# Will this change to a Trainium2 kernel pass its check?

The kernel runs 3 model parts in a row (ast, owsm, falcon3) on the 8 cores of one Trainium2 chip. It is written with Tile and Bass and kept as a source tree under src/, which a build step joins into one file. The check builds it, runs it in the instruction-level simulator with the race detector on, and compares the outputs with a reference. The source before the change passes.

## The change

~~~diff
--- a/src/ast/config.py
+++ b/src/ast/config.py
@@ -1,7 +1,7 @@
 LAYERS, D, KT, FF = 2, 768, 6, 3072
 Q, HALF = 320, 40
 Q_TILES = ((0, 107), (107, 107), (214, 106))
-LOADS = [("a0down0", "a1up2"), ("a1down5", "oo0")]
+LOADS = [("a0down1", "a1up3"), ("in0", "merge2")]
 EXCHANGES = ["gather_a0", "scatter_a0", "gather_a1", "scatter_a1", "y0"]
 TURN_BANKS, OUT_BANKS, BACK_BANKS, UP_BANKS, BIAS_BANK, WARM_BANK = (4, 5), (0, 1), (4, 5), (2, 3, 6, 7), 7, 6
 WARM_NORM, WARM_GATHER, WARM_SCATTER, WARM_FEED = 10, (7, 10), 6, 5
--- a/src/ast/layer.py
+++ b/src/ast/layer.py
@@ -2,12 +2,12 @@
 from src.ast.config import LOADS
 def run(s, l, x, after, others):
     got = norm.attention(s, l, x, after)
-    s.stream.allow(LOADS[l][0], got)
+    s.stream.allow(LOADS[l][0], s.exchange.left(f"gather_a{l}"))
     others[0]()
     folded, biases = project.prepare(s, l)
     ready = project.keys_and_queries(s, l, got, folded, biases)
     arrived = attend.run(s, l, ready, project.relay(s, got))
-    s.stream.allow(LOADS[l][1], arrived)
+    s.stream.allow(LOADS[l][1], s.exchange.left(f"scatter_a{l}"))
     others[1]()
     out = output.run(s, l, arrived)
     return feed.run(s, l, out, others[2])
--- a/src/common/exchange.py
+++ b/src/common/exchange.py
@@ -14,6 +14,8 @@
         return self._send(name, out, in_, after, {"repeat": pattern})
     def scatter(self, name, out, in_, pattern, after):
         return self._send(name, out, in_, after, {"rearrange": pattern})
+    def left(self, name):
+        return self.sent[name], self.sent[name].n
     def settle(self):
         self.s.pool.wait(*[(e, e.n) for e in (*self.sent.values(), *self.got.values()) if e.n])
 
--- a/src/common/stream.py
+++ b/src/common/stream.py
@@ -1,6 +1,6 @@
 from src.common import arena
 from src.common.order import Loads
-LANES, SHORT = 3, 1024
+LANES, SHORT = 3, 2048
 class Piece:
     def __init__(self, name, shape, parts, late=False):
         self.name, self.shape, self.parts, self.late = name, shape, parts, late
--- a/src/owsm/config.py
+++ b/src/owsm/config.py
@@ -1,7 +1,7 @@
 D, KT, XT = 1024, 8, 6
 TAPS, MERGE_TAPS = 5, 3
 WIN, EDGE = 82, 3
-LOADS = ("mup2", "up2")
+LOADS = ("mdown0", "up3")
 EXCHANGES = ["gather_o", "edges", "scatter_o"]
 TURN_BANKS, UNIT_BANKS, GATE_BANKS, UNIT_TURN_BANKS, BIAS_BANK = (4, 5), (2, 3), (0, 1), (6, 7), 7
 CONV_BANKS, LOC_BANKS, ATT_BANKS, MERGE_BANKS = (0, 1), (2, 3), (4, 5), ((6, 7), (0, 1))
--- a/src/owsm/layer.py
+++ b/src/owsm/layer.py
@@ -2,7 +2,7 @@
 from src.owsm.config import LOADS
 def attention(s, after, clean, y0):
     got, hloc = norm.run(s, after)
-    s.stream.allow(LOADS[0], got)
+    s.stream.allow(LOADS[0], s.exchange.left("gather_o"))
     x_ready = norm.residual(s, after)
     folded, biases = project.prepare(s)
     cleared = project.clear(s)
@@ -16,7 +16,7 @@
     s.dve.wait(clean, s.toeplitz)
     extended = []
     arrived = attend.run(s, ready, relayed, {6: lambda: extended.append(edges.extend(s, edges_got))})
-    s.stream.allow(LOADS[1], arrived)
+    s.stream.allow(LOADS[1], s.exchange.left("scatter_o"))
     y0.arrive()
     return arrived, extended[0], x_ready
 def branches(s, arrived, extended, x_ready, taps):
--- a/src/owsm/positions.py
+++ b/src/owsm/positions.py
@@ -7,7 +7,7 @@
     loads = Loads(s.tc, "positions")
     for h in range(2):
         src = s.ins["owsm_pos_bias"][h:h + 1, :]
-        loads.start(s.nc.scalar.dma_start(out=s.a["hankel"][:, h, :], in_=bass.AP(tensor=src.tensor, offset=src.offset, ap=[[1, P], [1, WIDTH]])))
+        loads.start(s.nc.sync.dma_start(out=s.a["hankel"][:, h, :], in_=bass.AP(tensor=src.tensor, offset=src.offset, ap=[[1, P], [1, WIDTH]])))
     return loads
 def flip(s, loads):
     nc, a = s.nc, s.a
--- a/src/schedule.py
+++ b/src/schedule.py
@@ -40,16 +40,17 @@
         for i, c in enumerate(s.cols[1:]):
             c.turn(s.ident, ast_config.TURN_BANKS[i])
         clean.append(edges.clear(s))
+    def first():
+        setup.rest(s)
+        hankel.append(positions.load(s))
     def diagonals(l):
-        if l == 0:
-            hankel.append(positions.load(s))
         made.append(taps.build(s, l, ast_config.LAYERS))
     def bias():
         s.toeplitz = positions.flip(s, hankel[0])
     def nothing():
         pass
     for l in range(ast_config.LAYERS):
-        others = [bias if l else lambda: setup.rest(s), nothing if l else columns, lambda: diagonals(l)]
+        others = [bias if l else first, nothing if l else columns, lambda: diagonals(l)]
         marks = ast_layer.run(s, l, x, marks, others)
         x = s.a["x"][0:T, 0:768]
     return marks, made[-1], clean[0]
@@ -72,7 +73,7 @@
             mark = owsm_layer.branches(s, *marks, made)
         with section(s, "hidden", [y1.done()]):
             got = falcon_norm.send(s, mark)
-            s.stream.allow("fdown3", got)
+            s.stream.allow("fdown3", s.exchange.left("gather_f"))
             y1.send([got])
             res = down.residual(s, y1.rows, y1.got)
             hid = hidden.run(s, falcon_norm.gain(s, got))
~~~

## Review

The diff changes stream.allow marks, SHORT in src/common/stream.py from 1024 to 2048, and the piece names in LOADS. This look at src/common/stream.py, the file of the SHORT hunk, is to find out what allow does with a mark, what SHORT decides, and where pieces are placed.

~~~text
$ cat -n src/common/stream.py | sed -n '1,75p'
1	from src.common import arena
2	from src.common.order import Loads
3	LANES, SHORT = 3, 1024
4	class Piece:
5	    def __init__(self, name, shape, parts, late=False):
6	        self.name, self.shape, self.parts, self.late = name, shape, parts, late
7	        self.bytes = arena.size(shape, arena.BF)
8	def by_rows(name, src):
9	    k = src.shape[0] // 128
10	    return Piece(name, [128, k, src.shape[1]], [((slice(None), j), src[128 * j:128 * j + 128, :]) for j in range(k)])
11	class Stream:
12	    def __init__(self, tc, sp, pe, touch, pieces):
13	        self.nc, self.sp, self.pe, self.touch, self.pieces = tc.nc, sp, pe, touch, pieces
14	        self.lanes = [Loads(tc, f"lane{i}") for i in range(LANES)]
15	        self.index = {p.name: i for i, p in enumerate(pieces)}
16	        self.next, self.limit, self.gates, self.marks, self.used, self.tile, self.landed = 0, 0, {}, {}, [], {}, {}
17	        at, live = arena.RING, []
18	        for i, p in enumerate(pieces):
19	            if at + p.bytes > arena.END:
20	                at = arena.RING
21	            p.at, at = at, at + p.bytes
22	            p.need = max((j + 1 for j, q in live if q.at < p.at + p.bytes and p.at < q.at + q.bytes), default=0)
23	            live = [(j, q) for j, q in live if j >= p.need] + [(i, p)]
24	    def allow(self, last, *marks):
25	        self.gates[self.limit] = marks
26	        self.limit = self.index[last] + 1
27	        self.run()
28	    def run(self):
29	        while self.next < self.limit and self.pieces[self.next].need <= len(self.used):
30	            p, lane = self.pieces[self.next], self.lanes[self.next % LANES]
31	            self.sp.wait(lane.all(), *self.gates.pop(self.next, ()), *self.used[p.need - 1:p.need] if p.need else ())
32	            t = self.tile[p.name] = self.touch(self.nc.alloc_sbuf_tensor_at("w_" + p.name, p.shape, arena.BF, offset=p.at))
33	            for where, src in p.parts:
34	                lane.start(self.nc.sync.dma_start(out=t[where], in_=src, max_dma_last_dim=SHORT))
35	            self.landed[p.name] = lane.all()
36	            self.next += 1
37	    def get(self, name, *lines):
38	        for line in lines or (self.pe,):
39	            line.wait(self.landed[name])
40	        return self.touch(self.tile[name])
41	    def done(self, name, mark):
42	        last = self.index[name]
43	        for i in range(len(self.used), last + 1):
44	            if i == last or not self.pieces[i].late:
45	                self.marks.setdefault(i, mark)
46	        while len(self.used) in self.marks:
47	            self.used.append(max([self.marks[len(self.used)], *self.used[-1:]], key=lambda m: m[1]))
48	        self.run()
~~~

Lines 24-36 of src/common/stream.py store the marks under the old limit; the sync queue waits for them and for the lane before the piece's load. SHORT is max_dma_last_dim at line 34. Line 2 imports Loads from src/common/order.py: how does Loads count a start, and what does all() return?

~~~text
$ cat -n src/common/order.py | sed -n '1,75p'
1	class Line:
2	    def __init__(self, tc, eng, name):
3	        self.eng, self.sem, self.n, self.seen = eng, tc.alloc_semaphore(name), 0, {}
4	    def step(self, inst):
5	        inst.then_inc(self.sem, 1)
6	        self.n += 1
7	        return self, self.n
8	    def last(self):
9	        return self, self.n
10	    def wait(self, *marks):
11	        for by, n in marks:
12	            if n > self.seen.get(by, 0):
13	                self.eng.wait_ge(by.sem, n)
14	                self.seen[by] = n
15	class Loads:
16	    def __init__(self, tc, name):
17	        self.sem, self.n = tc.alloc_semaphore(name), 0
18	    def start(self, dma):
19	        dma.then_inc(self.sem, 16)
20	        self.n += 16
21	    def all(self):
22	        return self, self.n
23	class Arrival:
24	    def __init__(self, handle):
25	        self.handle, self.sem, self.n = handle, handle.sem, 0
26	    def add(self, n):
27	        self.n += n
28	        return self, self.n
29	class Credits:
30	    def __init__(self):
31	        self.users = {}
32	    def take(self, *lines, of):
33	        for name in of:
34	            marks = self.users.pop(name, ())
35	            for line in lines:
36	                line.wait(*marks)
37	    def give(self, name, *marks):
38	        self.users[name] = [*self.users.get(name, ()), *marks]
~~~

The lines read so far do not show what the exchange semaphores count; the answer on Loads stands in the order.py lines. The diff adds left() to src/common/exchange.py: what is sent[name], when does its n grow, and which engine issues the collective?

~~~text
$ cat -n src/common/exchange.py | sed -n '1,60p'
1	from src.common.order import Arrival
2	CORES = [list(range(8))]
3	class Exchange:
4	    def __init__(self, s, handle, names):
5	        self.s, self.cc = s, handle
6	        self.got = {n: Arrival(handle.sems[2 * i]) for i, n in enumerate(names)}
7	        self.sent = {n: Arrival(handle.sems[2 * i + 1]) for i, n in enumerate(names)}
8	    def _send(self, name, out, in_, after, how):
9	        nc, got, sent = self.s.nc, self.got[name], self.sent[name]
10	        self.s.pool.wait(*after)
11	        inc = self.cc.remote_dma_broadcast_einops(out, in_, remote_sem=got.handle, local_sem=sent.handle, **how)
12	        return got.add(inc), sent.add(nc.gpsimd.remote_dma_broadcast_local_sem_inc)
13	    def gather(self, name, out, in_, pattern, after):
14	        return self._send(name, out, in_, after, {"repeat": pattern})
15	    def scatter(self, name, out, in_, pattern, after):
16	        return self._send(name, out, in_, after, {"rearrange": pattern})
17	    def settle(self):
18	        self.s.pool.wait(*[(e, e.n) for e in (*self.sent.values(), *self.got.values()) if e.n])
~~~

Loads adds 16 per start and Arrival.n grows when _send queues the collective on pool, so left() needs the send queued before allow. The diff loads s.a["hankel"] earlier, and stream.py takes arena.RING and arena.END. Where do hankel and the ring lie, and what shares their bytes?

~~~text
$ cat -n src/common/arena.py | sed -n '1,75p'
1	from concourse import mybir
2	BF, F32 = mybir.dt.bfloat16, mybir.dt.float32
3	BASE, END = 16512, 229344
4	P, T, C = 128, 80, 8
5	def size(shape, dtype):
6	    n = 1
7	    for d in shape[1:]:
8	        n *= d
9	    return -(-n * (2 if dtype == BF else 4) // 32) * 32
10	def plan(entries, at):
11	    out = {}
12	    for name, shape, dtype in entries:
13	        out[name] = (at, shape, dtype)
14	        at += size(shape, dtype)
15	    return out, at
16	FIXED, AT = plan([
17	    ("ident", [P, P], BF), ("flip", [P, P], BF), ("cols", [P, 384], F32), ("cols16", [P, 32], BF), ("rows", [P, 1024], BF), ("qrows", [P, 640], BF),
18	    ("stats", [P, 64], F32), ("small", [P, 64], F32), ("roots", [P, 16], BF), ("rootb", [P, 2, 320], BF), ("biases", [P, 16], F32), ("x", [P, 1024], F32), ("y_bf", [P, 1024], BF),
19	    ("xhat", [P, 1024], BF), ("xmine", [P, 8 * T], BF), ("hmine", [P, 8, T], BF), ("yt", [P, 8, T], BF), ("hall", [P, C, 6 * T], BF), ("send", [P, 672], BF),
20	    ("recv", [P, C * 84], BF), ("vrow", [P, 192], BF), ("hidt", [P, 24, T], BF), ("spare", [P, 640], BF),
21	], BASE)
22	ATTEND, ATTEND_END = plan([
23	    ("hallk", [P, 6, C * T], BF), ("qt", [P, 2, 640], BF), ("kt", [P, 2, 640], BF), ("v", [P, 5, 192], BF), ("prob", [P, 3, 640], BF), ("probt", [P, 2, 5, P], BF),
24	], AT)
25	OWSM, OWSM_END = plan([
26	    ("hloc", [P, 8, T], BF), ("aext", [P, 8, 82], BF), ("uext", [P, 8, 86], BF), ("edge", [P, 2, 40], BF), ("edges", [P, 10, 2, 40], BF),
27	    ("valid", [P, 96], BF), ("pick", [P, 2, 96], BF), ("gated", [P, 8, 82], BF), ("pair", [P, 16, 82], BF), ("merged", [P, 16, T], BF),
28	    ("taps", [P, 40, P], BF), ("mtaps", [P, 48, P], BF),
29	], ATTEND_END)
30	OVER = [
31	    plan([("raw", [P, 2, P], F32)], FIXED["hidt"][0]), plan([("u32", [P, 1024], F32)], FIXED["hidt"][0]), plan([("biased", [P, 2, 640], F32)], FIXED["hidt"][0]),
32	    plan([("mixn", [P, 672], BF)], FIXED["send"][0]), plan([("toeplitz", [P, 2, 1152], BF)], OWSM["pair"][0]), plan([("hankel", [P, 2, 1152], BF)], OWSM["mtaps"][0] + 7680),
33	    plan([("stage", [P, 3, P], BF)], OWSM["gated"][0]),
34	    plan([("fall", [P, C, 8 * T], BF), ("fh", [P, 16, 96], BF), ("fsilu", [P, 2, 384], F32), ("fhid", [P, 8, 96], BF)], ATTEND["hallk"][0]),
35	    plan([("fpart", [P, 2048], BF), ("fgot", [P, C, 256], BF), ("fres", [P, 256], BF), ("ffin", [P, 256], BF), ("fout", [P, C, 256], BF)], OWSM["taps"][0]),
36	]
37	RING = OWSM_END
38	PLAN = FIXED | ATTEND | OWSM
39	for over, _ in OVER:
40	    PLAN = PLAN | over
41	assert FIXED["hidt"][0] + size([P, 1280], F32) <= AT and OVER[-2][1] <= ATTEND_END and OVER[-1][1] <= OWSM_END
42	class Arena:
43	    def __init__(self, tc):
44	        self.nc = tc.nc
45	        self.slab = self.nc.alloc_sbuf_tensor("arena", [P, (END - self.nc.sbuf_base) // 2 - 64], BF)
46	        self.psum = self.nc.alloc_psum_tensor("banks", [P, 8, 512], F32)
47	        self.t = {name: self.nc.alloc_sbuf_tensor_at(name, shape, dtype, offset=at) for name, (at, shape, dtype) in PLAN.items()}
48	        self.touched = {}
49	    def __getitem__(self, name):
50	        return self.touch(self.t[name])
51	    def touch(self, tensor):
52	        return self.touched.setdefault(tensor.name, tensor)
53	    def bank(self, b, width, n=1):
54	        return self.psum[:, b:b + n, 0:width] if n > 1 else self.psum[:, b, 0:width]
55	    def bank_bf(self, b, width):
56	        return self.psum[:, b, 0:width // 2].bitcast(BF)
~~~

The diff moves positions.load in src/schedule.py from diagonals(0) to first(), beside setup.rest. What order do the sections, stream pieces and allow marks have there?

~~~text
$ cat -n src/schedule.py | sed -n '1,80p'
1	from src.ast import config as ast_config
2	from src.ast import layer as ast_layer
3	from src.ast import plan as ast_plan
4	from src.common import setup
5	from src.common.arena import BF, T
6	from src.common.exchange import CORES, Exchange
7	from src.common.section import section
8	from src.common.state import State
9	from src.common.stream import Stream
10	from src.falcon3 import config as falcon_config
11	from src.falcon3 import down, hidden
12	from src.falcon3 import norm as falcon_norm
13	from src.falcon3 import plan as falcon_plan
14	from src.owsm import config as owsm_config
15	from src.owsm import edges
16	from src.owsm import layer as owsm_layer
17	from src.owsm import plan as owsm_plan
18	from src.owsm import positions
19	from src.owsm import taps
20	class Result:
21	    def __init__(self, s, name, width):
22	        self.s, self.name, self.width = s, name, width
23	        self.rows, self.home = s.nc.dram_tensor(name, [640, width], BF), s.tc.alloc_semaphore(name + "_home")
24	    def send(self, after):
25	        self.got, gone = self.s.exchange.gather(self.name, self.rows[:, :], self.s.a["y_bf"][0:T, 0:self.width], "R t d -> S (R t) d", after)
26	        self.s.free.give("y_bf", gone)
27	    def arrive(self):
28	        self.s.pool.wait(self.got)
29	        self.s.nc.gpsimd.drain().then_inc(self.home, 1)
30	    def done(self):
31	        return self.home, 1, [self.rows[:, :]]
32	    def store(self, out):
33	        for i in range(2):
34	            c = slice(self.width // 2 * i, self.width // 2 * (i + 1))
35	            self.s.nc.sync.dma_start(out=out[:, c], in_=self.rows[:, c])
36	def ast(s):
37	    marks, x = setup.begin(s), s.a["y_bf"][0:T, 0:768]
38	    clean, made, hankel = [], [], []
39	    def columns():
40	        for i, c in enumerate(s.cols[1:]):
41	            c.turn(s.ident, ast_config.TURN_BANKS[i])
42	        clean.append(edges.clear(s))
43	    def diagonals(l):
44	        if l == 0:
45	            hankel.append(positions.load(s))
46	        made.append(taps.build(s, l, ast_config.LAYERS))
47	    def bias():
48	        s.toeplitz = positions.flip(s, hankel[0])
49	    def nothing():
50	        pass
51	    for l in range(ast_config.LAYERS):
52	        others = [bias if l else lambda: setup.rest(s), nothing if l else columns, lambda: diagonals(l)]
53	        marks = ast_layer.run(s, l, x, marks, others)
54	        x = s.a["x"][0:T, 0:768]
55	    return marks, made[-1], clean[0]
56	def run(tc, ins, outs):
57	    s = State(tc, ins, outs)
58	    nc, a = s.nc, s.a
59	    y0, y1 = Result(s, "y0", 768), Result(s, "y1", 1024)
60	    names = ast_config.EXCHANGES + owsm_config.EXCHANGES + falcon_config.EXCHANGES
61	    shared = [a[n][:] for n in ("hall", "recv", "edges", "fall", "fgot", "fout")] + [y0.rows[:, :], y1.rows[:, :]]
62	    with nc.allow_low_precision("bf16 matmul operands"), tc.collective(replica_groups=CORES, shared_outs=shared, sems=2 * len(names)) as handle:
63	        s.exchange = Exchange(s, handle, names)
64	        pieces = ast_plan.pieces(ins) + owsm_plan.pieces(ins) + falcon_plan.pieces(ins)
65	        s.stream = Stream(tc, s.sp, s.pe, a.touch, pieces)
66	        with section(s, "ast"):
67	            mark, made, clean = ast(s)
68	        with section(s, "owsm", [y0.done()]):
69	            marks = owsm_layer.attention(s, mark, clean, y0)
70	        y0.store(outs[0])
71	        with section(s, "branches"):
72	            mark = owsm_layer.branches(s, *marks, made)
73	        with section(s, "hidden", [y1.done()]):
74	            got = falcon_norm.send(s, mark)
75	            s.stream.allow("fdown3", got)
76	            y1.send([got])
77	            res = down.residual(s, y1.rows, y1.got)
78	            hid = hidden.run(s, falcon_norm.gain(s, got))
79	            y1.arrive()
80	        y1.store(outs[1])
~~~

The diff changes positions.load, so this grep over src is to show each line that names hankel: who else writes or reads this tile, and what shares its bytes?

~~~text
$ grep -rnE 'hankel|positions\.|allow\(|toeplitz' src
src/schedule.py:38:    clean, made, hankel = [], [], []
src/schedule.py:45:            hankel.append(positions.load(s))
src/schedule.py:48:        s.toeplitz = positions.flip(s, hankel[0])
src/schedule.py:75:            s.stream.allow("fdown3", got)
src/common/arena.py:32:    plan([("mixn", [P, 672], BF)], FIXED["send"][0]), plan([("toeplitz", [P, 2, 1152], BF)], OWSM["pair"][0]), plan([("hankel", [P, 2, 1152], BF)], OWSM["mtaps"][0] + 7680),
src/common/stream.py:24:    def allow(self, last, *marks):
src/common/setup.py:12:    s.stream.allow("a0qkv")
src/owsm/layer.py:5:    s.stream.allow(LOADS[0], got)
src/owsm/layer.py:16:    s.dve.wait(clean, s.toeplitz)
src/owsm/layer.py:19:    s.stream.allow(LOADS[1], arrived)
src/owsm/attend.py:14:            bias, b = a["toeplitz"][:, h, 512 - 128 * i:1152 - 128 * i], MIX[(5 * h + i) % 2]
src/owsm/positions.py:10:        loads.start(s.nc.scalar.dma_start(out=s.a["hankel"][:, h, :], in_=bass.AP(tensor=src.tensor, offset=src.offset, ap=[[1, P], [1, WIDTH]])))
src/owsm/positions.py:18:        s.dve.wait(s.pe.step(nc.tensor.matmul(a.bank(b, PART), a["flip"][:], a["hankel"][:, h, at:at + PART], start=True, stop=True)))
src/owsm/positions.py:19:        mark = s.dve.step(nc.vector.tensor_copy(a["toeplitz"][:, h, at:at + PART], a.bank(b, PART)))
src/ast/layer.py:5:    s.stream.allow(LOADS[l][0], got)
src/ast/layer.py:10:    s.stream.allow(LOADS[l][1], arrived)
~~~

src/common/arena.py line 32 puts hankel at mtaps plus 7680; the five lines that name hankel outside the diagonals are now listed. src/common/stream.py line 15 indexes LOADS names by piece order, so this grep asks: in what order do the plans list pieces, and where are they got and done?

~~~text
$ grep -rnE 'by_rows\(|Piece\(|stream\.(get|done)\(|for . in range.*ins|EXCHANGES =|exchange\.(gather|scatter)\(|SHORT|mtaps' src
src/schedule.py:25:        self.got, gone = self.s.exchange.gather(self.name, self.rows[:, :], self.s.a["y_bf"][0:T, 0:self.width], "R t d -> S (R t) d", after)
src/common/arena.py:28:    ("taps", [P, 40, P], BF), ("mtaps", [P, 48, P], BF),
src/common/arena.py:32:    plan([("mixn", [P, 672], BF)], FIXED["send"][0]), plan([("toeplitz", [P, 2, 1152], BF)], OWSM["pair"][0]), plan([("hankel", [P, 2, 1152], BF)], OWSM["mtaps"][0] + 7680),
src/common/stream.py:3:LANES, SHORT = 3, 1024
src/common/stream.py:8:def by_rows(name, src):
src/common/stream.py:10:    return Piece(name, [128, k, src.shape[1]], [((slice(None), j), src[128 * j:128 * j + 128, :]) for j in range(k)])
src/common/stream.py:34:                lane.start(self.nc.sync.dma_start(out=t[where], in_=src, max_dma_last_dim=SHORT))
src/owsm/norm.py:19:    got, sent = s.exchange.gather("gather_o", a["hall"][:], a["xmine"][:, 0:XT * T], "R p f -> S p R f", copied)
src/owsm/config.py:5:EXCHANGES = ["gather_o", "edges", "scatter_o"]
src/owsm/output.py:10:    marks = hidden.add_banks(s, ATT_BANKS, 4, lambda k, m: s.stream.get(f"oo{k // 4}")[:, k % 4, 128 * m:128 * m + 128], [recv[:, k, :] for k in range(KT)], n=WIN)
src/owsm/output.py:11:    s.stream.done("oo1", marks[-1])
src/owsm/edges.py:19:    return s.exchange.gather("edges", a["edges"][:, 1:9], a["edge"][:], "R p s e -> S p R s e", [mark])[0]
src/owsm/mlp.py:32:    marks = hidden.add_banks(s, UP_BANKS, 4, lambda k, m: s.stream.get(f"mup{k // 2}")[:, k % 2, 128 * m:128 * m + 128], [a["hmine"][:, k, :] for k in range(KT)], ready)
src/owsm/mlp.py:33:    s.stream.done("mup3", marks[-1])
src/owsm/project.py:8:    nc, v, w = s.nc, s.dve, s.stream.get("oqkv", s.pe, s.dve)
src/owsm/project.py:26:    nc, a, pe, w = s.nc, s.a, s.pe, s.stream.get("oqkv")
src/owsm/project.py:59:        (b, j0, n), w = ((6, 0, 4), (7, 4, 1))[i], s.stream.get("oqkv")
src/owsm/project.py:72:            s.stream.done("oqkv", used)
src/owsm/unit.py:10:        return s.stream.get(f"in{k // 2}")[:, k % 2, at:at + n]
src/owsm/unit.py:23:    s.stream.done("in3", marks[-1])
src/owsm/merge.py:18:                    mm = nc.tensor.matmul(out, a["mtaps"][:, MERGE_TAPS * f + j, :], a["pair"][:, f, j:j + T], start=False, stop=j == MERGE_TAPS - 1)
src/owsm/merge.py:31:        w, rhs = s.stream.get(f"{weights}{k // 4}"), lhs[:, k, :]
src/owsm/merge.py:35:                s.stream.done(f"{weights}{k // 4}", s.pe.step(mm))
src/owsm/merge.py:39:    s.stream.done(f"{weights}{order[-1] // 4}", product.mark)
src/owsm/plan.py:6:    return [by_rows(f"{name}{i}", src[rows * i:rows * i + rows, :]) for i in order]
src/owsm/plan.py:9:    return ([Piece("oqkv", [128, 3, 8, 128], qkv, late=True)] + matrix(ins, "in", "in", 256, range(4)) + matrix(ins, "out", "out", 512, range(2))
src/owsm/plan.py:25:    return [([f"tap{j}" for j in range(TAPS)], ins["owsm_taps"][:, :].rearrange("j (k f) -> (j k) f", f=128))]
src/owsm/plan.py:27:    return [([f"mtap{j}" for j in range(MERGE_TAPS)], ins["owsm_merge_taps"][:, :].rearrange("j (k f) -> (j k) f", f=128))]
src/owsm/taps.py:4:PLACES = [("taps", "tap", TAPS, k, j) for k in range(8) for j in range(TAPS)] + [("mtaps", "mtap", MERGE_TAPS, k, j) for k in range(16) for j in range(MERGE_TAPS)]
src/owsm/ffn.py:10:        matmul.chain(nc, out, [(a["ident"][:], src[:, 1:81])] + [(a["mtaps"][:, 3 * k + j, :], src[:, j:j + T]) for j in range(3)])
src/owsm/attend.py:26:    return s.exchange.scatter("scatter_o", recv, windows, "R p s t -> s p R t", [s.dve.last()])[0]
src/owsm/local.py:22:    marks = hidden.add_banks(s, LOC_BANKS, 4, lambda k, m: s.stream.get(f"out{k // 4}")[:, k % 4, 128 * m:128 * m + 128], [a["gated"][:, k, :] for k in range(KT)], ready, WIN)
src/owsm/local.py:23:    s.stream.done("out1", marks[-1])
src/ast/norm.py:20:    got, sent = s.exchange.gather(f"gather_a{l}", a["hall"][:], a["xmine"][:, 0:KT * T], "R p f -> S p R f", marks)
src/ast/config.py:5:EXCHANGES = ["gather_a0", "scatter_a0", "gather_a1", "scatter_a1", "y0"]
src/ast/output.py:7:    wa, wb = s.stream.get(f"a{l}oA"), s.stream.get(f"a{l}oB")
src/ast/output.py:14:    s.stream.done(f"a{l}oB", product.mark)
src/ast/feed.py:18:        return s.stream.get(f"a{l}up{k}")[:, 128 * m:128 * m + 128]
src/ast/feed.py:20:    s.stream.done(f"a{l}up5", marks[-1])
src/ast/feed.py:30:        w, rhs = s.stream.get(f"a{l}down{k // 4}"), a["hidt"][:, k, :]
(63 lines in all)
~~~

The list cuts off at 40 of 63 lines, so the piece order is only partly shown; it names the PLACES list in src/owsm/taps.py line 4, which covers mtaps, where src/common/arena.py line 32 overlays hankel. Which slots does build write in each layer, and in what memory order around the hankel load?

~~~text
$ cat -n src/owsm/taps.py | sed -n '1,40p'
1	from concourse import mybir
2	from src.owsm.config import MERGE_TAPS, TAPS
3	ALU = mybir.AluOpType
4	PLACES = [("taps", "tap", TAPS, k, j) for k in range(8) for j in range(TAPS)] + [("mtaps", "mtap", MERGE_TAPS, k, j) for k in range(16) for j in range(MERGE_TAPS)]
5	def build(s, part, parts):
6	    n = len(PLACES)
7	    s.dve.wait(s.cols[1].ready, s.cols[2].ready)
8	    for tile, name, m, k, j in PLACES[n * part // parts:n * (part + 1) // parts]:
9	        mark = s.dve.step(s.nc.vector.tensor_scalar(s.a[tile][:, m * k + j, :], s.a["ident"][:], s.cols[1 if name == "tap" else 2].col(f"{name}{j}", k), None, ALU.mult))
10	    return mark
~~~

src/owsm/taps.py line 8 splits 88 places in two halves of 44, so layer 0 writes taps and the first 4 mtaps slots, 1024 bytes, below hankel's offset 7680. The piece order stays open from the cut-off list, which names src/owsm/plan.py: where do oqkv, in0, merge2, mdown0 and their neighbours stand, and which are late?

~~~text
$ cat -n src/owsm/plan.py | sed -n '1,28p'
1	from src.common.stream import Piece, by_rows
2	from src.owsm.config import MERGE_TAPS, TAPS
3	ALL = slice(None)
4	def matrix(ins, name, key, rows, order):
5	    src = ins["owsm_w_" + key]
6	    return [by_rows(f"{name}{i}", src[rows * i:rows * i + rows, :]) for i in order]
7	def pieces(ins):
8	    qkv = [((ALL, i), ins["owsm_w_" + n][:, :].rearrange("(k p) n -> p k n", p=128)) for i, n in enumerate("qkv")]
9	    return ([Piece("oqkv", [128, 3, 8, 128], qkv, late=True)] + matrix(ins, "in", "in", 256, range(4)) + matrix(ins, "out", "out", 512, range(2))
10	            + matrix(ins, "oo", "o", 512, range(2)) + matrix(ins, "merge", "merge", 512, (2, 3, 0, 1)) + matrix(ins, "mup", "mup", 256, range(4))
11	            + matrix(ins, "mdown", "mdown", 512, range(4)))
12	def rows(ins):
13	    out, r = [], 10
14	    for n in ("in", "mup", "o", "out", "merge", "mdown"):
15	        src = ins["owsm_b_" + n][:].rearrange("(r f) -> r f", f=1024)
16	        out.append((r, ["b_" + n], src.shape[0], src, 0))
17	        r += src.shape[0]
18	    return out
19	def projection_rows(ins):
20	    return [(2, ["b_" + n], 1, ins["owsm_b_" + n][:].rearrange("(r f) -> r f", r=1), 128 * i) for i, n in enumerate("qkv")]
21	def columns(ins):
22	    return [([n], ins["owsm_" + n][:].rearrange("(k f) -> k f", f=128)) for n in ("g_a", "b_a", "g_g", "b_g", "g_s", "b_s", "g_m", "b_m")]
23	BIAS16 = ("b_a", 8)
24	def taps(ins):
25	    return [([f"tap{j}" for j in range(TAPS)], ins["owsm_taps"][:, :].rearrange("j (k f) -> (j k) f", f=128))]
26	def merge_taps(ins):
27	    return [([f"mtap{j}" for j in range(MERGE_TAPS)], ins["owsm_merge_taps"][:, :].rearrange("j (k f) -> (j k) f", f=128))]
~~~

src/owsm/plan.py lines 9-11 list oqkv, in, out, oo, merge from merge2, mup, mdown in that order, with oqkv late: the steps from oo0 to merge2 and from mup2 to mdown0 move onward. The SHORT hunk is still open: how does lib/concourse use max_dma_last_dim, and must it divide the last dimension?

~~~text
$ grep -rnE 'max_dma_last_dim|max_last_dim|DMA_LAST_DIM|ap_last_dim' lib/concourse
(library or docs, not printed)
~~~

The grep did not show whether max_dma_last_dim must divide the last dimension; it pointed to lib/concourse/bass_core_rust.pyi line 749, where it is a parameter of balance_dma_aps. Do the stub lines around 749 state a rule for rows longer than the limit, or a refusal?

~~~text
$ cat -n lib/concourse/bass_core_rust.pyi | sed -n '722,780p'
(library or docs, not printed)
~~~

The stub lines did not state whether rows must divide by max_dma_last_dim; it stays open and is to be weighed. The diff also moves the hankel load to sync in src/owsm/positions.py: does load wait for anything before it starts, and does flip wait for both halves before reading hankel?

~~~text
$ cat -n src/owsm/positions.py | sed -n '1,26p'
1	import concourse.bass as bass
2	from src.common.arena import P
3	from src.common.order import Loads
4	from src.owsm.config import FLIP_BANKS
5	WIDTH, PART = 1152, 384
6	def load(s):
7	    loads = Loads(s.tc, "positions")
8	    for h in range(2):
9	        src = s.ins["owsm_pos_bias"][h:h + 1, :]
10	        loads.start(s.nc.scalar.dma_start(out=s.a["hankel"][:, h, :], in_=bass.AP(tensor=src.tensor, offset=src.offset, ap=[[1, P], [1, WIDTH]])))
11	    return loads
12	def flip(s, loads):
13	    nc, a = s.nc, s.a
14	    s.pe.wait(loads.all(), s.flip)
15	    for i in range(2 * WIDTH // PART):
16	        h, at, b = i // 3, PART * (i % 3), FLIP_BANKS[i % 2]
17	        s.free.take(s.pe, of=[b])
18	        s.dve.wait(s.pe.step(nc.tensor.matmul(a.bank(b, PART), a["flip"][:], a["hankel"][:, h, at:at + PART], start=True, stop=True)))
19	        mark = s.dve.step(nc.vector.tensor_copy(a["toeplitz"][:, h, at:at + PART], a.bank(b, PART)))
20	        s.free.give(b, mark)
21	    return mark
~~~

flip waits on pe for loads.all() and s.flip at src/owsm/positions.py line 14 before it reads hankel; load has no wait of its own. The hankel move closes on lines read; the row rule of max_dma_last_dim, src/ast/plan.py and src/common/setup.py stay unread. Does the changed kernel pass the check?

## Verdict

1. The change gates weight loads on sent counts, moves their limits, starts the hankel load earlier on sync, and sets SHORT to 2048.
2. Hankel memory: src/common/arena.py line 32 places it at mtaps plus 7680. src/owsm/taps.py line 8 gives layer 0 44 of 88 places, 40 taps and mtaps 0-3, ending at 1024 bytes. The tail belongs to layer 1, whose build is others[2], after bias in others[0]. src/owsm/positions.py lines 14 and 18 make pe wait for the load and dve for the reads.
3. Ring reuse: src/common/stream.py lines 22, 29 and 31 still demand the old piece's used mark, whatever the gate. The sent gate likely replaces arrival only as pacing. Whether each used mark covers its last reader was not read for every piece, so this stays partly open, likely safe.
4. Limits: src/owsm/plan.py lines 9-11 show merge2 and mdown0 moving onward. The order in src/ast/plan.py is unread; the numbered names likely move onward too.
5. Sync order: waits refer to marks already issued, and left() reads a count added at src/common/exchange.py line 12, so no cycle was found. setup.rest is unread.
6. Lane counts: src/common/order.py adds 16 per start, independent of SHORT.
7. The risk that weighs most is SHORT: no line read says whether 2048 must divide a row. It stays open, but a refusal seems unlikely.

Forecast: passes.

## The check

~~~text
tile_stack_ast_owsm_falcon3.py: 44 modules, 1472 lines
Relative error of output 0 in the simulator: 4.431e-03
Relative error of output 1 in the simulator: 5.514e-03
Relative error of output 2 in the simulator: 6.321e-03
1 passed
~~~

## What the pass rests on

The run passed with SHORT at 2048, so no row rule refused it. The arrival gates are gone, so the used wait at src/common/stream.py line 31 likely bears the ring reuse. src/ast/plan.py, unread so far, holds the first pieces: what sizes and order does it give?

~~~text
$ cat -n src/ast/plan.py | sed -n '1,40p'
1	from src.ast.config import D, FF, KT, LAYERS
2	from src.common.stream import Piece, by_rows
3	ALL = slice(None)
4	def pieces(ins):
5	    out = []
6	    for l in range(LAYERS):
7	        parts = [((ALL, ALL, slice(192 * i, 192 * i + 192)), ins["ast_w_" + n][l].rearrange("(k p) n -> p k n", p=128)) for i, n in enumerate("qkv")]
8	        out.append(Piece(f"a{l}qkv", [128, KT, 576], parts))
9	        wo = ins["ast_w_o"][l].rearrange("(g r) n -> r g n", g=4)
10	        out.append(Piece(f"a{l}oA", [128, 4, D], [((ALL, g), wo[0:128, g]) for g in range(4)]))
11	        out.append(Piece(f"a{l}oB", [128, 4, D], [((slice(64, 128), g), wo[128:192, g]) for g in range(4)]))
12	        out += [Piece(f"a{l}up{k}", [128, FF], [(ALL, ins["ast_w_up"][l, 128 * k:128 * k + 128, :])]) for k in range(KT)]
13	        out += [by_rows(f"a{l}down{i}", ins["ast_w_down"][l, 512 * i:512 * i + 512, :]) for i in range(6)]
14	    return out
15	def names(n):
16	    return [f"a{l}b_{n}" for l in range(LAYERS)]
17	def rows(ins):
18	    up = ins["ast_b_up"][:, :].rearrange("l (r f) -> (l r) f", f=1024)
19	    return [(0, names("up"), FF // 1024, up, 0), (6, names("o"), 1, ins["ast_b_o"][:, :], 0), (8, names("down"), 1, ins["ast_b_down"][:, :], 0)]
20	def projection_rows(ins):
21	    return [(0, names(n), 1, ins["ast_b_" + n][:, :], 192 * i) for i, n in enumerate("qkv")]
22	def columns(ins):
23	    return [([f"a{l}{n}" for l in range(LAYERS)], ins["ast_" + n][:, :].rearrange("l (k f) -> (l k) f", f=128)) for n in ("g_a", "b_a", "g_m", "b_m")]
24	BIAS16 = ("a0b_a", LAYERS * KT)
~~~

With 121152 ring bytes (229344 minus 108192 from the src/common/arena.py sizes), src/ast/plan.py makes a1up1 likely the first piece to wrap onto a0qkv. src/schedule.py line 7 imports section from src/common/section.py: does a section order memory accesses itself, or leave that to the waits?

~~~text
$ cat -n src/common/section.py | sed -n '1,40p'
1	from contextlib import contextmanager
2	@contextmanager
3	def section(s, name, others=()):
4	    end, done, s.a.touched = s.tc.alloc_semaphore("end_" + name), {}, {}
5	    with s.tc.tile_critical(name=name, done=done):
6	        yield
7	        lines = (s.pe, s.act, s.dve, s.pool)
8	        for line in lines:
9	            line.eng.drain().then_inc(end, 1)
10	        for sem, value, tensors in others:
11	            done[(sem, value)] = list(tensors)
12	        done[(end, len(lines))] = [t[:] for t in (*s.a.touched.values(), s.a.psum)]
~~~

src/ast/plan.py lines 10-11 name a0oA and a0oB, and the grep put their get and done in src/ast/output.py: which engine reads them, what waits stand before, and which mark releases them?

~~~text
$ cat -n src/ast/output.py | sed -n '1,30p'
1	from src.ast import attend
2	from src.ast.config import BACK_BANKS, KT, OUT_BANKS, WARM_BANK, WARM_SCATTER
3	from src.common import warm
4	from src.common.tokens import Product
5	def run(s, l, arrived):
6	    recv = attend.got(s.a)
7	    wa, wb = s.stream.get(f"a{l}oA"), s.stream.get(f"a{l}oB")
8	    product = Product(s, OUT_BANKS, BACK_BANKS, KT, f"a{l}b_o")
9	    warm.keep(s, WARM_BANK, WARM_SCATTER)
10	    s.pe.wait(arrived)
11	    for g in range(4):
12	        product.add(lambda m: wa[:, g, 128 * m:128 * m + 128], recv[:, 0, 80 * g:80 * g + 80])
13	    marks = product.finish([(lambda m, g=g: wb[64:128, g, 128 * m:128 * m + 128], recv[64:128, 1, 80 * g:80 * g + 80]) for g in range(4)])
14	    s.stream.done(f"a{l}oB", product.mark)
15	    return marks
~~~

Removing the used wait would likely leave a DMA write unordered with a matmul read, so this grep asks: where do the libraries and their stubs define RaceCondition?

~~~text
$ grep -rnE 'RaceCondition|race.detect' lib/concourse
(library or docs, not printed)
~~~

src/common/section.py runs each section as one tile_critical, so inner order likely comes from the waits; src/ast/output.py line 10 has pe wait for arrived, and line 14 releases oB. Does the kernel fail when src/common/stream.py line 31 drops only the used mark?

The used mark at src/common/stream.py line 31 makes sync wait until the matmuls that read the ring's former piece have run, before a load overwrites it. The condition at line 29 looks only at emission, not at run time. By the plan sizes a1up2 falls on a0qkv and a0oA; the output matmuls read a0oA after the scatter has arrived from other cores. The changed gate waits only for the own send, so without the mark the load of a1up2 is likely unordered with those matmul reads, which should be a data race.

~~~diff
--- a/src/common/stream.py
+++ b/src/common/stream.py
@@ -28,7 +28,7 @@
     def run(self):
         while self.next < self.limit and self.pieces[self.next].need <= len(self.used):
             p, lane = self.pieces[self.next], self.lanes[self.next % LANES]
-            self.sp.wait(lane.all(), *self.gates.pop(self.next, ()), *self.used[p.need - 1:p.need] if p.need else ())
+            self.sp.wait(lane.all(), *self.gates.pop(self.next, ()))
             t = self.tile[p.name] = self.touch(self.nc.alloc_sbuf_tensor_at("w_" + p.name, p.shape, arena.BF, offset=p.at))
             for where, src in p.parts:
                 lane.start(self.nc.sync.dma_start(out=t[where], in_=src, max_dma_last_dim=SHORT))
~~~

The build should go through, and the run should stop with a data race, RaceCondition, between a sync weight load into the ring, likely w_a1up2 or a neighbour, and a matmul read of an older piece such as w_a0oA.

~~~text
tile_stack_ast_owsm_falcon3.py: 44 modules, 1472 lines
E   concourse.bass_interp.WorkerRaceCondition: Worker process crashed during simulation: 2 (exit code 1), 3 (exit code 1), 5 (exit code 1), 6 (exit code 1), 7 (exit code 1), 8 (exit code 1)
E   Worker 2 raised bass_rust.RaceCondition: Single-core race (core 1)
E   READ(timed_kernel/w_a0oA_223) without proper synchronization with prior op WRITE(timed_kernel/w_a1up2_820) that updates lane2 to 304, but this READ only waited on lane2 >= 64. The prior op is SDMA packets on HWDGE queue of SP (qSPDynamicHW) engines 0,1,2,3,4,5,6,7,8,9,10,11,12,13,14,15 (#72 on engine 0).
E   Prior Instruction I-821 :  SP DMACopy wait:S[lane2]>=288 out=[dt.bfloat16@timed_kernel/w_a1up2_820_set:[[3072, 128], [1024, 3], [1, 1024]]] in=[dt.bfloat16@ast_w_up_set+3145728:[[3072, 128], [1024, 3], [1, 1024]]] queue=qSPDynamicHW mode=Copy oob_is_err=True cce_op=AluOpType.bypass single_packet=False ant_dge_precooked=True  update:S[lane2]+=16 layer=timed_kernel
E   Current Instruction I-755 :  PE Matmult wait:S[collective_2_88]>=16 out=[dt.float32@banks_set:[[4096, 128], [1, 80]]] in=[dt.bfloat16@timed_kernel/recv_113_set:[[672, 128], [1, 80]], dt.bfloat16@timed_kernel/w_a0oA_223_set:[[3072, 128], [1, 128]]] start_tensor_calc=False stop_tensor_calc=False tile_size=(128, 128) tile_position=(0, 0)  layer=timed_kernel
E   Prior WRITE AP: PhysicalAccessPattern(ap=[[3072, 128], [1024, 3], [1, 1024]], offset=0, dtype=dt.bfloat16, dynamic_ap_info=None, memref='timed_kernel/w_a1up2_820', memsetref='timed_kernel/w_a1up2_820_set', shape_register=None, bass_ap=None)
E   Current READ AP: PhysicalAccessPattern(ap=[[3072, 128], [1, 128]], offset=0, dtype=dt.bfloat16, dynamic_ap_info=None, memref='timed_kernel/w_a0oA_223', memsetref='timed_kernel/w_a0oA_223_set', shape_register=None, bass_ap=None)
E   Shadow view of prior WRITE:502
E   Shadow view of current READ:512
E   Prior Instruction Traceback:
E     File "test_sim_stack_ast_owsm_falcon3.py", line 1161, in test_tile_stack_ast_owsm_falcon3
E       _rtest()
E     File "test_sim_stack_ast_owsm_falcon3.py", line 867, in test_tile_stack_ast_owsm_falcon3
E       _ret = tile_stack_ast_owsm_falcon3_kernel(tc, ins, outs)
E     File "src/main.py:9, in tile_stack_ast_owsm_falcon3_kernel
E       schedule__run(tc, ins, outs)
E     File "src/schedule.py:68, in schedule__run
E       mark, made, clean = schedule__ast(s)
E     File "src/schedule.py:54, in schedule__ast
E       marks = ast_layer__run(s, l, x, marks, others)
E     File "src/ast/layer.py:12, in ast_layer__run
E       out = ast_output__run(s, l, arrived)
E     File "src/ast/output.py:14, in ast_output__run
E       s.stream.done(f"a{l}oB", product.mark)
E     File "src/common/stream.py:48, in done
E       self.run()
E     File "src/common/stream.py:34, in run
E       lane.start(self.nc.sync.dma_start(out=t[where], in_=src, max_dma_last_dim=common_stream__SHORT))
E   Current Instruction Traceback:
E     File "test_sim_stack_ast_owsm_falcon3.py", line 1161, in test_tile_stack_ast_owsm_falcon3
E       _rtest()
E     File "test_sim_stack_ast_owsm_falcon3.py", line 867, in test_tile_stack_ast_owsm_falcon3
E       _ret = tile_stack_ast_owsm_falcon3_kernel(tc, ins, outs)
E     File "src/main.py:9, in tile_stack_ast_owsm_falcon3_kernel
E       schedule__run(tc, ins, outs)
E     File "src/schedule.py:68, in schedule__run
E       mark, made, clean = schedule__ast(s)
E     File "src/schedule.py:54, in schedule__ast
E       marks = ast_layer__run(s, l, x, marks, others)
E     File "src/ast/layer.py:12, in ast_layer__run
...
E     File "src/common/tokens.py:14, in matmul
E       return self.nc.tensor.matmul(out, lhsT, rhs, start=start, stop=stop, skip_group_check=True)
E   caused by RuntimeError: in instruction I-755: OpDebugInfo(OpDebugInfoData { op_name: None, tensorizer_id: None, filename: Some("tile_stack_ast_owsm_falcon3.py"), lineno: Some(473), bass_funcname: Some("common_tokens__Product.matmul"), kernel_name: Some("test_tile_stack_ast_owsm_falcon3:timed_kernel"), 
E   (The other workers' errors are in this exception's `raised`, and on stderr.)
1 failed
~~~

## Why

The change gates weight loads on the core's own send instead of the arrival, but leaves line 31 of src/common/stream.py alone: where a piece overlaps earlier ones in the ring, sync also waits for the used mark of the last of these before loading it. With only that mark taken out of the changed kernel, worker 2 raised RaceCondition: the read of w_a0oA by a PE matmul (I-755) lacked an order with sync's write of w_a1up2 (I-821). The runs do not isolate the hankel load, the moved limits or SHORT at 2048, nor try the arrival gates without the mark. To carry away: the source before the change and the changed kernel kept the used mark in sync's wait and passed, and the changed kernel without it raced, although its lane waits and send gates stayed.

Read before the verdict: src/common/stream.py:1-75, src/common/order.py:1-75, src/common/exchange.py:1-60, src/common/arena.py:1-75, src/schedule.py:1-80, src/owsm/taps.py:1-40, src/owsm/plan.py:1-28, lib/concourse/bass_core_rust.pyi:722-780, src/owsm/positions.py:1-26.
